# Will this change to a Trainium2 kernel pass its check?

The kernel runs 3 model parts in a row (granite350, mixerl, yuan) on the 8 cores of one Trainium2 chip. It is written with Tile and Bass and kept as a source tree under src/, which a build step joins into one file. The check builds it, runs it in the instruction-level simulator with the race detector on, and compares the outputs with a reference. The source before the change passes.

## The change

~~~diff
--- a/src/granite350/attention.py
+++ b/src/granite350/attention.py
@@ -16,15 +16,16 @@
     for t, zeros in zip(scores.ORDER, (0, 5, 3, 4)):
         scores.unit(S, nc, k, 0, t)
         warm.keep(S, nc, k, 6, zeros)
-    S.pe.wait(*st.ready[1][0])
+    for q in range(2):
+        S.pe.wait(*st.ready[q][0])
     scores.rows(S, nc, k, 0)
     nothing = lambda: None
     for kv in range(4):
         u = [lambda t=t: scores.unit(S, nc, k, kv + 1, t) for t in scores.ORDER]
         rows = lambda: scores.rows(S, nc, k, kv + 1)
         between = [
-            [nothing, u[0], lambda: project(S, nc, k), u[1], lambda: (u[2](), u[3]()), rows],
-            [nothing, lambda: turn(S, nc, k), u[0], u[1], lambda: (u[2](), u[3]()), rows],
+            [nothing, u[0], u[1], lambda: (u[2](), u[3]()), lambda: project(S, nc, k), rows],
+            [nothing, nothing, lambda: turn(S, nc, k), u[0], u[1], lambda: (u[2](), u[3](), rows())],
             [nothing, u[0], u[1], u[2], u[3], rows],
             [nothing, lambda: flip(S, nc, k, 0), nothing, nothing, nothing, nothing],
         ][kv]
--- a/src/granite350/front.py
+++ b/src/granite350/front.py
@@ -15,7 +15,7 @@
     S.dve.mark(nc.vector.memset(m.kT[64:128], 0.0))
     S.pe.wait(S.pool, ident)
     S.pe.wait(S.dve, zeros)
-    warm.keep(S, nc, k, 5, 16)
+    warm.keep(S, nc, k, 5, 8)
     S.dve.settle(nc.vector.tensor_copy(c.cols[:, 0:16], c.gains[0][:]))
     ss = norms.square_sum(S, nc, m.junk0[:], m.x[:], k.ss1)
     S.pool.wait(S.act, ss)
@@ -34,6 +34,7 @@
     for h in range(2):
         S.pe.wait(S.dve, flipped[h])
         done = accumulate(S, nc, ar.bank(2)[:, 0:256], [(m.hT[:, i, :], w[:, i, :]) for i in range(4 * h, 4 * h + 4)], first=h == 0, last=h == 1)
+    warm.keep(S, nc, k, 5, 20)
     S.dve.wait(S.pe, done)
     S.dve.wait(S.pool, r1)
     a, b = m.rope_a[:, 0:256], m.rope_b[:, 0:256]
--- a/src/granite350/keys.py
+++ b/src/granite350/keys.py
@@ -6,14 +6,16 @@
     srcs = [m.kall[:, b, 128 * kp : 128 * kp + 128] for b in range(8)]
     t = transpose.blocks(S, nc, c.ident, [bank[:, 128 * b : 128 * b + 128] for b in range(8)], srcs)
     marks = []
-    for q, (line, copy) in enumerate(((S.act, nc.scalar.copy), (S.dve, nc.vector.tensor_copy))):
+    for q, (line, copy) in enumerate(((S.dve, nc.vector.tensor_copy), (S.act, nc.scalar.copy))):
         line.wait(S.pe, t)
         dst = m.kT[0:64, 2 * kp + q].rearrange("p b t -> p (b t)")
         marks.append((line, line.mark(copy(dst, bank[64 * q : 64 * q + 64, :]))))
     return marks
 def values(S, nc, k):
-    m = k.g
-    done = S.pool.mark(nc.gpsimd.tensor_copy(m.vx[:, :, :, 0:64], m.vall[:].rearrange("p j (k e) -> p j k e", k=4)))
+    m, done = k.g, []
+    for kp in range(2):
+        src = m.vall[:, :, 128 * kp : 128 * kp + 128].rearrange("p j (k e) -> p j k e", k=2)
+        done += [S.pool.mark(nc.gpsimd.tensor_copy(m.vx[:, :, 2 * kp : 2 * kp + 2, 0:64], src))] * 2
     S.leave(S.pool, m.vx, m.vall)
     return done
 
--- a/src/granite350/order.py
+++ b/src/granite350/order.py
@@ -8,15 +8,15 @@
     own = [(nc.sync, tile, k.sems[n], [(tile[:], src[:].unsqueeze(0).broadcast_to((128, 128)))]) for n, (tile, src) in k.rows.items()]
     x, cos, sin = (front.own_rows(k, n, t) for n, t in (("x", g.x), ("cos", k.cos), ("sin", k.sin)))
     rows_to_all = dict(repeat="R (j i) f -> S (i R) j f", sizes={"i": 16})
-    k.stream.batch(gains[0], x, "w_k", cos, sin, "w_v")
+    k.stream.batch(gains[0], x, "w_k", cos, sin, "w_q0")
     with k.beats.section("granite_front") as S:
         front.run(S, nc, k)
     ex.send(g.kall[:], g.kr[:], **rows_to_all)
+    k.stream.batch("w_q1", sent=(g.kr,))
     with k.beats.section("granite_query") as S:
         query.run(S, nc, k)
     ex.send(g.vall[:], g.v[:], **rows_to_all)
-    k.stream.batch("w_q1", sent=(g.kr, g.v))
-    k.stream.batch("w_o1", gains[1], rows, *own, "y_in1", behind=(g.kall, g.vall))
+    k.stream.batch("w_o1", gains[1], rows, *own, "y_in1", behind=(g.kall, g.vall), sent=(g.v,))
     with k.beats.section("granite_own") as S:
         attention.run(S, nc, k)
         mixout.run(S, nc, k)
--- a/src/granite350/probs.py
+++ b/src/granite350/probs.py
@@ -36,7 +36,7 @@
     m, st = k.g, k.attn
     q = len(PACKS) * kv + i
     out = context(k, kv)
-    S.pe.wait(S.pool, st.vx_ready)
+    S.pe.wait(S.pool, st.vx_ready[kv])
     S.pe.wait(S.act, st.exp_done[q])
     for b, at, n in spans(PACKS[i]):
         for t in range(4 - n, 4):
--- a/src/granite350/query.py
+++ b/src/granite350/query.py
@@ -7,11 +7,11 @@
     S.pool.settle(nc.gpsimd.memset(m.kT[64:65], 1.0))
     S.leave(S.pool, m.kT)
     S.dve.wait(S.pe, project(S, nc, k, 0, 0))
+    warm.keep(S, nc, k, 5, 4)
     w_v = k.stream.tiles["w_v"]
     S.act.wait(S.pe, accumulate(S, nc, ar.bank(3)[:, 0:256], [(m.hT[:, i, :], w_v[:, i, :]) for i in range(8)]))
     S.act.mark(nc.scalar.activation(m.v[:], ar.bank(3)[:, 0:256], ACT.Copy, scale=k.r1))
     S.leave(S.act, m.v)
-    warm.keep(S, nc, k, 5, 6)
     S.dve.settle(products(nc, k, 0, 0))
     ready = (S.dve, S.dve.mark(combine(nc.vector, k, 0)))
     for kv in range(2):
~~~

## Review

The diff reorders batches in order.py: w_q0 replaces w_v in the first batch, w_q1 moves before the query section, and w_v vanishes from the listing. This look opens order.py, named in the diff, to ask which names the stream batches and sends carry before the change and in what order the sections run.

~~~text
$ cat -n src/granite350/order.py | sed -n '1,60p'
1	from src.granite350 import attention, front, mixout, mlp, query
2	from src.results import blank
3	from src.yuan import fold
4	def run(k):
5	    nc, g, c, ex = k.nc, k.g, k.consts, k.ex
6	    gains = [(eng, c.gains[i], k.sems[n], list(c.gain_loads(2 * i, 2 * i + 2))) for i, (eng, n) in enumerate(((nc.scalar, "gains"), (nc.sync, "late")))]
7	    rows = (nc.sync, c.raw, k.sems["rows"], list(c.row_loads()))
8	    own = [(nc.sync, tile, k.sems[n], [(tile[:], src[:].unsqueeze(0).broadcast_to((128, 128)))]) for n, (tile, src) in k.rows.items()]
9	    x, cos, sin = (front.own_rows(k, n, t) for n, t in (("x", g.x), ("cos", k.cos), ("sin", k.sin)))
10	    rows_to_all = dict(repeat="R (j i) f -> S (i R) j f", sizes={"i": 16})
11	    k.stream.batch(gains[0], x, "w_k", cos, sin, "w_v")
12	    with k.beats.section("granite_front") as S:
13	        front.run(S, nc, k)
14	    ex.send(g.kall[:], g.kr[:], **rows_to_all)
15	    with k.beats.section("granite_query") as S:
16	        query.run(S, nc, k)
17	    ex.send(g.vall[:], g.v[:], **rows_to_all)
18	    k.stream.batch("w_q1", sent=(g.kr, g.v))
19	    k.stream.batch("w_o1", gains[1], rows, *own, "y_in1", behind=(g.kall, g.vall))
20	    with k.beats.section("granite_own") as S:
21	        attention.run(S, nc, k)
22	        mixout.run(S, nc, k)
23	        mlp.own(S, nc, k)
24	    ex.pair(g.xr[:], g.xo[:])
25	    k.stream.batch("y_in4", behind=(g.xr,), sent=(g.xo,))
26	    with k.beats.section("blank") as S:
27	        blank(S, nc, k)
28	    with k.beats.section("granite_other") as S:
29	        mlp.carry(k)
30	        S.act.wait(S.dve, c.turn_rows(S, nc, k.arena.bank(3)))
31	        mlp.hidden(S, nc, k, 1, lambda: fold.run(S, nc, k, (0, 1)))
32	        mlp.down(S, nc, k, lambda: fold.run(S, nc, k, (2, 3)))
33	    k.stream.batch("y_in7")
34	    ex.pair(g.got[:], g.part[:])
35	    with k.beats.section("granite_output") as S:
36	        mlp.output(S, nc, k)
~~~

Lines 11, 18 and 19 of order.py show the batches around the first sections, which open at lines 12, 15 and 20; after the change w_v is named in no batch there although query.py reads k.stream.tiles of w_v. This look follows the names batch, w_v, w_q0 and w_q1 over src/ to ask where the stream defines a batch and which file adds the weights.

~~~text
$ grep -rnE 'def batch|w_v|w_q0|w_q1|w_q\b|w_o1|w_k\b|stream *=|class Stream|vx_ready|import arena|class Arena' src
src/common/arena.py:9:class Arena:
src/common/stream.py:4:class Stream:
src/common/stream.py:11:    def batch(self, *items, behind=(), sent=()):
src/setup.py:31:    k.stream = Stream(ar, tc)
src/granite350/query.py:10:    w_v = k.stream.tiles["w_v"]
src/granite350/query.py:11:    S.act.wait(S.pe, accumulate(S, nc, ar.bank(3)[:, 0:256], [(m.hT[:, i, :], w_v[:, i, :]) for i in range(8)]))
src/granite350/query.py:19:    S.leave(S.pe, m.hT, m.qr, k.consts.ident, k.consts.zeros, *ar.pairs, k.stream.tiles["w_q0"], w_v)
src/granite350/query.py:28:    wq = k.stream.tiles[f"w_q{n}"]
src/granite350/probs.py:39:    S.pe.wait(S.pool, st.vx_ready)
src/granite350/order.py:11:    k.stream.batch(gains[0], x, "w_k", cos, sin, "w_v")
src/granite350/order.py:18:    k.stream.batch("w_q1", sent=(g.kr, g.v))
src/granite350/order.py:19:    k.stream.batch("w_o1", gains[1], rows, *own, "y_in1", behind=(g.kall, g.vall))
src/granite350/front.py:33:    w = k.stream.tiles["w_k"]
src/granite350/plan.py:49:        parts = [(rows("w_q", h, slice(512 * n, 512 * n + 512)), lambda t, h=h: t[:, 4 * h : 4 * h + 4, :]) for h in range(2)]
src/granite350/plan.py:50:        stream.add(f"w_q{n}", [128, 8, 512], parts)
src/granite350/plan.py:51:    narrow("w_k")
src/granite350/plan.py:53:    narrow("w_v")
src/granite350/attention.py:6:        self.ready, self.vx_ready, self.packs = {}, 0, 0
src/granite350/attention.py:15:    st.vx_ready = keys.values(S, nc, k)
src/granite350/attention.py:33:    S.leave(S.pe, m.hT, k.stream.tiles["w_q1"], m.kall, m.kT, m.qT, m.mrow, m.vx, m.qr, m.mixN, c.ident, c.mask, c.maskT, c.zeros, *m.p)
src/build.py:3:The modules import each other as usual, by full path: "from src.common.arena import place", "from src.common import arena".
~~~

The grep answered that Stream and batch are defined in src/common/stream.py at lines 4 and 11, and that plan.py adds the weights. This look reads stream.py to ask how a batch name is expanded, on which queues, where each weight tile is placed, and how sent and behind order loads.

~~~text
$ cat -n src/common/stream.py | sed -n '1,60p'
1	from src.common.arena import SLOT, SLOTS
2	from src.common.types import BF
3	RINGS = 16
4	class Stream:
5	    def __init__(self, arena, tc):
6	        self.tc, self.nc, self.arena, self.n, self.batches = tc, tc.nc, arena, 0, 0
7	        self.sems = [tc.alloc_semaphore(f"ring{i}") for i in range(RINGS)]
8	        self.plan, self.tiles = [], {}
9	    def add(self, name, shape, parts, slot=None):
10	        self.plan.append((name, shape, parts, len(self.plan) % SLOTS if slot is None else slot))
11	    def batch(self, *items, behind=(), sent=()):
12	        self.batches += 1
13	        done = {}
14	        with self.tc.tile_critical(name=f"stream{self.batches}", done=done):
15	            for nop, buffers in ((self.nc.sync.keepalive_nop, behind), (self.nc.sync.clobber_nop, sent)):
16	                if buffers:
17	                    nop([self.nc.sync.lower_ap(b[:]) for b in buffers])
18	            for item in items:
19	                for eng, tile, sem, copies in self._upto(item) if isinstance(item, str) else [item]:
20	                    for out, src in copies:
21	                        eng.dma_start(out=out, in_=src).then_inc(sem, 16)
22	                    done.setdefault((sem, 16 * len(copies)), []).extend([tile[:], *(b[:] for b in (*behind, *sent))])
23	                    behind = sent = ()
24	    def place(self, n):
25	        name, shape, parts, slot = self.plan[n]
26	        if name not in self.tiles:
27	            self.tiles[name] = self.arena.place(name, shape, BF, SLOT * slot)
28	        return self.tiles[name]
29	    def _upto(self, last):
30	        name = None
31	        while name != last:
32	            name, shape, parts, slot = self.plan[self.n]
33	            tile = self.place(self.n)
34	            yield self.nc.sync, tile, self.sems[self.n % RINGS], [(part(tile), src) for src, part in parts]
35	            self.n += 1
~~~

The grep answered that plan.py lines 49 to 53 add w_q, w_k and w_v to the stream. This look reads plan.py to ask in which order the weights are added and what memory the tiles k.g such as kr, kall, v and kT are given.

~~~text
$ cat -n src/granite350/plan.py | sed -n '1,75p'
1	from types import SimpleNamespace
2	from src.common.arena import RECV
3	from src.common.types import BF, F32
4	ORDER = "(h p k) -> p h k"
5	def tensors(ar):
6	    def at(cell, name, shape, dtype=BF, at=0):
7	        return ar.cell(cell, "g_" + name, shape, dtype, at)
8	    return SimpleNamespace(
9	        x=at("x", "x", [128, 1024]),
10	        y0=at("y0", "y0", [128, 1024]),
11	        hT=at("hT", "hT", [128, 8, 128]),
12	        rope_a=at("rope_a", "rope_a", [128, 1024], F32),
13	        rope_b=at("rope_b", "rope_b", [128, 1024], F32),
14	        kr=at("kr", "kr", [128, 256]),
15	        v=at("v", "v", [128, 256]),
16	        qr=at("qr", "qr", [128, 1024]),
17	        vx=at("vx", "vx", [128, 8, 4, 65]),
18	        kT=at("kT", "kT", [128, 4, 8, 128]),
19	        qT=at("qT", "qT", [128, 4, 8, 4, 16]),
20	        p=[at("p", f"p{i}", [128, 512], at=1024 * i) for i in range(4)],
21	        mixT=at("mixT", "mixT", [128, 2, 4, 128]),
22	        mixN=at("mixN", "mixN", [128, 2, 4, 2, 64]),
23	        small=at("small", "small", [128, 64], F32),
24	        mrow=at("small", "mrow", [128, 16], at=256),
25	        junk0=at("mixT", "junk0", [128, 1024]),
26	        x1=at("rope_a", "x1", [128, 1024], F32),
27	        hidT=at("rope_b", "hidT", [128, 4, 4, 128]),
28	        x1b=at("qr", "x1b", [128, 1024]),
29	        xs=at("xs", "xs", [128, 1024]),
30	        xo=at("xo", "xo", [128, 1026]),
31	        sg=[at("p", f"sg{i}", [128, 512], F32, 2048 * i) for i in range(2)],
32	        hid=[at("mixN", f"hid{i}", [128, 512], at=1024 * i) for i in range(2)],
33	        junk=at("qT", "junk", [128, 1024]),
34	        part=at("part", "part", [128, 1024]),
35	        xr=ar.place("g_xr", [128, 1026], BF, RECV + 22592),
36	        got=ar.place("g_got", [128, 1024], BF, RECV + 16448),
37	        kall=ar.place("g_kall", [128, 8, 256], BF, RECV),
38	        vall=ar.place("g_vall", [128, 8, 256], BF, RECV + 4096),
39	    )
40	def tile(x, t):
41	    return x.rearrange("p (h c k) -> p h k c", h=2, k=4)[:, t // 4, t % 4, :]
42	def loads(stream, w):
43	    def rows(name, h, cols=slice(0, 1024)):
44	        return w[name].rearrange("(h p k) n -> p h k n", h=2, k=4)[:, h, :, cols]
45	    def narrow(name):
46	        part = (w[name].rearrange("(h p k) n -> p h (k n)", h=2, k=4), lambda t: t[:].rearrange("p (h k) n -> p h (k n)", h=2))
47	        stream.add(name, [128, 8, 256], [part])
48	    def queries(n):
49	        parts = [(rows("w_q", h, slice(512 * n, 512 * n + 512)), lambda t, h=h: t[:, 4 * h : 4 * h + 4, :]) for h in range(2)]
50	        stream.add(f"w_q{n}", [128, 8, 512], parts)
51	    narrow("w_k")
52	    queries(0)
53	    narrow("w_v")
54	    queries(1)
55	    wo = w["w_o"].rearrange("(kp kv g e) n -> kp kv e g n", kp=2, kv=2, g=4)
56	    for kp in range(2):
57	        stream.add(f"w_o{kp}", [128, 4, 1024], [(wo[kp, kv], lambda t, kv=kv: t[64 * kv : 64 * kv + 64]) for kv in range(2)])
58	    for name in ("w_gate", "w_up"):
59	        for h in range(2):
60	            stream.add(f"{name}{h}", [128, 4, 1024], [(rows(name, h), lambda t: t[:])])
61	    down = w["w_down"].rearrange("(f p k) n -> f p k n", f=2, k=4)
62	    for f in range(2):
63	        stream.add(f"w_down{f}", [128, 4, 1024], [(down[f], lambda t: t[:])])
~~~

The grep answered that the arena class begins at src/common/arena.py line 9, and stream lines use it through setup.py line 31. This look reads arena.py to ask how tiles get addresses, and which may share bytes.

~~~text
$ cat -n src/common/arena.py | sed -n '1,70p'
1	from src.common.types import F32, U8
2	SLOT, SLOTS = 8192, 13
3	RING, CONST, RECV, WORK = 0, 106496, 110592, 163328
4	END = 212832
5	CELLS = dict(
6	    x=2048, y0=2048, hT=2048, rope_a=4096, rope_b=4096, kr=512, v=512, qr=2048, vx=4160, kT=8192, qT=4096, p=4096,
7	    mixT=2048, mixN=2048, small=512, small2=512, xs=2080, xo=2080, part=2048,
8	)
9	class Arena:
10	    def __init__(self, nc, stack):
11	        self.nc = nc
12	        self.base = -(-nc.sbuf_base // 32) * 32
13	        stack.enter_context(nc.sbuf_tensor("arena", [128, END], U8))
14	        at, self.cells = WORK, {}
15	        for name, size in CELLS.items():
16	            self.cells[name] = (at, at + size)
17	            at += size
18	        assert at <= END, at
19	        self.pairs = [nc.alloc_psum_tensor(f"pair{i}", [128, 1024], F32) for i in range(4)]
20	    def place(self, name, shape, dtype, offset):
21	        return self.nc.alloc_sbuf_tensor_at(name, list(shape), dtype, offset=self.base + offset)
22	    def cell(self, cell, name, shape, dtype, at=0, wide=False):
23	        a, b = self.cells[cell]
24	        size = 4 if dtype == F32 else 2
25	        for d in shape[1:]:
26	            size *= d
27	        assert wide or a + at + size <= b, (name, at, size)
28	        return self.place(name, shape, dtype, a + at)
29	    def bank(self, i):
30	        return self.pairs[i // 2][:, 512 * (i % 2) : 512 * (i % 2) + 512]
31	class Region:
32	    def __init__(self, arena, start, end):
33	        self.arena, self.at, self.end = arena, start, end
34	    def __call__(self, name, shape, dtype, size):
35	        n = size
36	        for d in shape[1:]:
37	            n *= d
38	        t = self.arena.place(name, shape, dtype, self.at)
39	        self.at += -(-n // 32) * 32
40	        assert self.at <= self.end, (name, self.at, self.end)
41	        return t
~~~

Lines 24 to 35 of stream.py and 51 to 63 of plan.py show that a batch loads planned weights in order, up to the named one, so batch w_q1 would carry w_v and w_q1; SLOT positions taken by default repeat after 13 (stream.py line 10, arena.py line 2). Open hazards: those slots' previous tenants, waits on the send of kr, the split vx mark, and the swapped kT copies. This look reads attention.py: which marks order the kT and vx readers?

~~~text
$ cat -n src/granite350/attention.py | sed -n '1,75p'
1	from src.common import transpose, warm
2	from src.common.types import ACT, BF
3	from src.granite350 import keys, probs, query, scores
4	class State:
5	    def __init__(self):
6	        self.ready, self.vx_ready, self.packs = {}, 0, 0
7	        self.max_done, self.rows_done, self.exp_done, self.values_done = {}, {}, {}, {}
8	        self.normed, self.bank_free, self.mix_ready = {}, {}, {}
9	def run(S, nc, k):
10	    m, c, ar = k.g, k.consts, k.arena
11	    k.attn = st = State()
12	    for q, mark in enumerate(keys.turn(S, nc, k, 0, 4)):
13	        st.ready[q] = [mark]
14	    warm.keep(S, nc, k, 6, 6)
15	    st.vx_ready = keys.values(S, nc, k)
16	    for t, zeros in zip(scores.ORDER, (0, 5, 3, 4)):
17	        scores.unit(S, nc, k, 0, t)
18	        warm.keep(S, nc, k, 6, zeros)
19	    S.pe.wait(*st.ready[1][0])
20	    scores.rows(S, nc, k, 0)
21	    nothing = lambda: None
22	    for kv in range(4):
23	        u = [lambda t=t: scores.unit(S, nc, k, kv + 1, t) for t in scores.ORDER]
24	        rows = lambda: scores.rows(S, nc, k, kv + 1)
25	        between = [
26	            [nothing, u[0], lambda: project(S, nc, k), u[1], lambda: (u[2](), u[3]()), rows],
27	            [nothing, lambda: turn(S, nc, k), u[0], u[1], lambda: (u[2](), u[3]()), rows],
28	            [nothing, u[0], u[1], u[2], u[3], rows],
29	            [nothing, lambda: flip(S, nc, k, 0), nothing, nothing, nothing, nothing],
30	        ][kv]
31	        probs.head(S, nc, k, kv, between)
32	    nc.scalar.preload_act_table(ACT.Silu)
33	    S.leave(S.pe, m.hT, k.stream.tiles["w_q1"], m.kall, m.kT, m.qT, m.mrow, m.vx, m.qr, m.mixN, c.ident, c.mask, c.maskT, c.zeros, *m.p)
34	    S.leave(S.act, m.kT, m.qT, *m.p)
35	    S.leave(S.dve, m.kT, m.qT, m.mrow, m.mixN, m.mixT, m.small, m.rope_a, m.rope_b, k.cos, k.sin)
36	    S.leave(S.pool, m.qr, m.rope_a, m.rope_b)
37	def project(S, nc, k):
38	    st = k.attn
39	    st.bank_free[1], st.rotated = query.second(S, nc, k, 7)
40	def turn(S, nc, k):
41	    st = k.attn
42	    S.pe.wait(S.dve, st.max_done[7])
43	    marks = keys.turn(S, nc, k, 1, 0)
44	    marks += [query.turn(S, nc, k, kv, kv, st.rotated) for kv in (2, 3)]
45	    st.ready[2] = st.ready[3] = marks
46	def flip(S, nc, k, kp):
47	    m, c, st = k.g, k.consts, k.attn
48	    S.pe.wait(S.dve, st.max_done[15])
49	    S.pe.wait(S.dve, st.normed[2 * kp + 1])
50	    marks = []
51	    for half, (line, copy) in enumerate(((S.act, nc.scalar.copy), (S.dve, nc.vector.tensor_copy))):
52	        bank = k.arena.bank(2 * kp + half).bitcast(BF)
53	        srcs = [m.mixN[:, kp, t].rearrange("p a e -> p (a e)") for t in (2 * half, 2 * half + 1)]
54	        line.wait(S.pe, transpose.blocks(S, nc, c.ident, [bank[:, 0:128], bank[:, 128:256]], srcs))
55	        src = bank[:, 0:256].rearrange("p (j g i) -> p g j i", j=4, g=4)
56	        out = m.mixT[:, kp].rearrange("p g (j i) -> p g j i", j=8)[:, :, 4 * half : 4 * half + 4, :]
57	        marks.append((line, line.mark(copy(out, src))))
58	    st.mix_ready[kp] = marks
~~~

Unless add is given a slot, stream.py line 10 takes it from the count of earlier plan entries, which those lines did not show. This look follows add, leave, keepalive_nop, clobber_nop and section over src/ to ask which entries precede w_k and where sections, sends and waits are defined.

~~~text
$ grep -rnE '\.add\(|\.batch\(|def (leave|wait|mark|settle|section|send|pair|keep|run|accumulate|blocks|place)\b|_nop|loads\(' src
src/schedule.py:6:def run(tc, ins, outs):
src/common/transpose.py:1:def blocks(S, nc, ident, out, sources):
src/common/warm.py:1:def keep(S, nc, k, bank, count):
src/common/section.py:4:    def mark(self, inst):
src/common/section.py:8:    def settle(self, inst):
src/common/section.py:11:    def wait(self, line, n):
src/common/section.py:29:    def leave(self, line, *tensors):
src/common/section.py:36:    def section(self, name):
src/common/reduce.py:2:def run(S, nc, ident, bank, parts, residual, out):
src/common/arena.py:20:    def place(self, name, shape, dtype, offset):
src/common/stream.py:15:            for nop, buffers in ((self.nc.sync.keepalive_nop, behind), (self.nc.sync.clobber_nop, sent)):
src/common/stream.py:24:    def place(self, n):
src/common/consts.py:25:    def gain_loads(self, a, b):
src/common/consts.py:28:    def row_loads(self):
src/common/matmul.py:1:def accumulate(S, nc, out, pairs, first=True, last=True):
src/common/exchange.py:8:    def send(self, out, src, **pattern):
src/common/exchange.py:18:    def pair(self, out, src):
src/setup.py:32:    granite_plan.loads(k.stream, k.w)
src/setup.py:34:    mixer_plan.loads(k.stream, mw, "m_tok", "m_up")
src/setup.py:36:    mixer_plan.loads(k.stream, mw, "m_down")
src/granite350/query.py:5:def run(S, nc, k):
src/granite350/order.py:4:def run(k):
src/granite350/order.py:6:    gains = [(eng, c.gains[i], k.sems[n], list(c.gain_loads(2 * i, 2 * i + 2))) for i, (eng, n) in enumerate(((nc.scalar, "gains"), (nc.sync, "late")))]
src/granite350/order.py:7:    rows = (nc.sync, c.raw, k.sems["rows"], list(c.row_loads()))
src/granite350/order.py:11:    k.stream.batch(gains[0], x, "w_k", cos, sin, "w_v")
src/granite350/order.py:18:    k.stream.batch("w_q1", sent=(g.kr, g.v))
src/granite350/order.py:19:    k.stream.batch("w_o1", gains[1], rows, *own, "y_in1", behind=(g.kall, g.vall))
src/granite350/order.py:25:    k.stream.batch("y_in4", behind=(g.xr,), sent=(g.xo,))
src/granite350/order.py:33:    k.stream.batch("y_in7")
src/granite350/front.py:10:def run(S, nc, k):
src/granite350/mixout.py:6:def run(S, nc, k):
src/granite350/plan.py:42:def loads(stream, w):
src/granite350/plan.py:47:        stream.add(name, [128, 8, 256], [part])
src/granite350/plan.py:50:        stream.add(f"w_q{n}", [128, 8, 512], parts)
src/granite350/plan.py:57:        stream.add(f"w_o{kp}", [128, 4, 1024], [(wo[kp, kv], lambda t, kv=kv: t[64 * kv : 64 * kv + 64]) for kv in range(2)])
src/granite350/plan.py:60:            stream.add(f"{name}{h}", [128, 4, 1024], [(rows(name, h), lambda t: t[:])])
src/granite350/plan.py:63:        stream.add(f"w_down{f}", [128, 4, 1024], [(down[f], lambda t: t[:])])
src/granite350/attention.py:9:def run(S, nc, k):
src/build.py:29:            out.add(n.name)
src/build.py:36:                out.add(n.id)
(62 lines in all)
~~~

The grep did not show who precedes w_k, but named section.py, and setup.py line 32 for the loads. Attention.py lines 26, 39, 43 show project, which the diff places after all four units of head 1, using bank 7, and turn, still ahead of the units of head 2, using banks from 0. The hazard is a PSUM bank shared by project and a score unit. This look reads query.py: which banks and waits do second, run and turn use?

~~~text
$ cat -n src/granite350/query.py | sed -n '1,70p'
1	from src.common import transpose, warm
2	from src.common.matmul import accumulate
3	from src.common.types import ACT, BF
4	from src.granite350 import rope
5	def run(S, nc, k):
6	    m, ar = k.g, k.arena
7	    S.pool.settle(nc.gpsimd.memset(m.kT[64:65], 1.0))
8	    S.leave(S.pool, m.kT)
9	    S.dve.wait(S.pe, project(S, nc, k, 0, 0))
10	    w_v = k.stream.tiles["w_v"]
11	    S.act.wait(S.pe, accumulate(S, nc, ar.bank(3)[:, 0:256], [(m.hT[:, i, :], w_v[:, i, :]) for i in range(8)]))
12	    S.act.mark(nc.scalar.activation(m.v[:], ar.bank(3)[:, 0:256], ACT.Copy, scale=k.r1))
13	    S.leave(S.act, m.v)
14	    warm.keep(S, nc, k, 5, 6)
15	    S.dve.settle(products(nc, k, 0, 0))
16	    ready = (S.dve, S.dve.mark(combine(nc.vector, k, 0)))
17	    for kv in range(2):
18	        turn(S, nc, k, kv, 6 + kv, ready)
19	    S.leave(S.pe, m.hT, m.qr, k.consts.ident, k.consts.zeros, *ar.pairs, k.stream.tiles["w_q0"], w_v)
20	    S.leave(S.dve, m.rope_a, m.rope_b, m.qr, m.qT, m.small, k.cos, k.sin, ar.pairs[0], ar.pairs[3])
21	    S.leave(S.act, m.qT, m.small, ar.pairs[1], ar.pairs[3])
22	def second(S, nc, k, bank):
23	    S.dve.wait(S.pe, project(S, nc, k, 1, bank))
24	    emptied = S.dve, S.dve.mark(products(nc, k, 1, bank))
25	    S.pool.wait(*emptied)
26	    return emptied, (S.pool, S.pool.mark(combine(nc.gpsimd, k, 1)))
27	def project(S, nc, k, n, bank):
28	    wq = k.stream.tiles[f"w_q{n}"]
29	    return accumulate(S, nc, k.arena.bank(bank), [(k.g.hT[:, i, :], wq[:, i, :]) for i in range(8)])
30	def products(nc, k, n, bank):
31	    half = slice(512 * n, 512 * n + 512)
32	    return rope.products(nc, k, k.arena.bank(bank), k.g.rope_a[:, half], k.g.rope_b[:, half])
33	def combine(eng, k, n):
34	    half = slice(512 * n, 512 * n + 512)
35	    return rope.combine(eng, k.g.qr[:, half], k.g.rope_a[:, half], k.g.rope_b[:, half])
36	def turn(S, nc, k, kv, bank, ready):
37	    m, c = k.g, k.consts
38	    line, copy = ((S.act, nc.scalar.copy), (S.dve, nc.vector.tensor_copy))[kv % 2]
39	    bank = k.arena.bank(bank).bitcast(BF)
40	    S.pe.wait(*ready)
41	    srcs = [m.qr[:, 256 * kv + 64 * g : 256 * kv + 64 * g + 64] for g in range(4)]
42	    t = transpose.blocks(S, nc, c.ident, [bank[0:64, 128 * g : 128 * g + 128] for g in range(4)], srcs)
43	    line.wait(S.pe, t)
44	    src = bank[0:64, 0:512].rearrange("p (g j i) -> p g j i", g=4, i=16)
45	    return line, line.mark(copy(m.qT[0:64, kv].rearrange("p j g i -> p g j i"), src))
~~~

Query.py lines 22 to 35, with attention.py line 39, show that second projects into bank 7, then waits for products; the lines show no wait by the tensor engine for that bank to be empty. The diff now runs this after units 2 and 3. This look reads scores.py, used by attention.py line 17, to ask which banks unit and rows write and what they wait on.

~~~text
$ cat -n src/granite350/scores.py | sed -n '1,60p'
1	from src.common.types import ALU, AX
2	ORDER = (3, 2, 1, 0)
3	def unit(S, nc, k, kv, t):
4	    m, c, st = k.g, k.consts, k.attn
5	    u, turn = 4 * kv + t, 4 * kv + ORDER.index(t)
6	    pair, n = k.arena.pairs[turn % 2], 256 * (t + 1)
7	    S.pe.wait(S.dve, st.max_done.get(turn - 2, 0))
8	    for mark in st.ready[kv]:
9	        S.pe.wait(*mark)
10	    lhsT = m.qT[:, kv, 2 * t : 2 * t + 2].rearrange("p j g i -> p (j g i)")
11	    keys = m.kT[:, kv].rearrange("p b t -> p (b t)")
12	    for a in range(0, n, 512):
13	        b = min(a + 512, n)
14	        nc.tensor.matmul(pair[:, a:b], lhsT=lhsT, rhs=keys[:, a:b], start=True, stop=b < n)
15	    diag = pair[:, 256 * t : n]
16	    last = nc.tensor.matmul(diag, lhsT=c.ident[:], rhs=c.mask[:].rearrange("p b t -> p (b t)"), start=False, stop=True)
17	    S.dve.wait(S.pe, S.pe.mark(last))
18	    inst = nc.vector.tensor_reduce(m.mrow[:, u : u + 1], pair[:, 0:n], axis=AX.X, op=ALU.max, negate=True)
19	    st.max_done[turn] = S.dve.mark(inst)
20	def rows(S, nc, k, kv):
21	    m, c, st = k.g, k.consts, k.attn
22	    out = k.arena.bank(6 + kv % 2)[0:1, :]
23	    S.pe.wait(*st.bank_free.get(kv, (S.dve, 0)))
24	    S.pe.wait(S.dve, st.max_done[4 * kv + 3])
25	    for t in range(4):
26	        u = 4 * kv + t
27	        last = nc.tensor.matmul(out[:, 128 * t : 128 * t + 128], lhsT=m.mrow[:, u : u + 1], rhs=c.ident[:], start=True, stop=True)
28	    S.act.wait(S.pe, S.pe.mark(last))
29	    st.rows_done[kv] = S.act.mark(nc.scalar.copy(m.qT[64:65, kv].rearrange("p j g i -> p (j g i)"), out))
~~~

Scores.py lines 6 and 22 answer that unit writes pairs 0 and 1 and rows writes bank 6 or 7, with bank_free waited for at line 23, so project's bank 7 meets no unit. Open: who in probs.head writes banks 6, 7 or 0 to 3 at each step. This look reads probs.py, changed by the diff, for banks and waits.

~~~text
$ cat -n src/granite350/probs.py | sed -n '1,75p'
1	from src.common.types import ACT, ALU
2	from src.granite350 import config as C
3	PACKS = ((0,), (1,), (2, 6), (3, 7), (4, 5))
4	def spans(pack):
5	    at = 0
6	    for b in pack:
7	        yield b, at, 4 - b // 2
8	        at += 128 * (4 - b // 2)
9	def head(S, nc, k, kv, between):
10	    st = k.attn
11	    S.pe.wait(S.act, st.rows_done[kv])
12	    for i, pack in enumerate(PACKS):
13	        between[i]()
14	        _scores(S, nc, k, kv, pack)
15	        if i:
16	            _values(S, nc, k, kv, i - 1)
17	    between[-1]()
18	    _values(S, nc, k, kv, len(PACKS) - 1)
19	    _normalize(S, nc, k, kv)
20	def _scores(S, nc, k, kv, pack):
21	    m, c, st = k.g, k.consts, k.attn
22	    q = st.packs
23	    bank = k.arena.bank(4 + q % 2)
24	    S.pe.wait(S.act, st.exp_done.get(q - 2, 0))
25	    for b, at, n in spans(pack):
26	        rhs = m.qT[:, kv, 2 * (b // 2) :].rearrange("p j g i -> p (j g i)")
27	        nc.tensor.matmul(bank[:, at : at + 128 * n], lhsT=m.kT[:, kv, b, :], rhs=rhs, start=True, stop=False)
28	        last = nc.tensor.matmul(bank[:, at : at + 128], lhsT=c.ident[:], rhs=c.maskT[:, b % 2, :], start=False, stop=True)
29	    S.act.wait(S.pe, S.pe.mark(last))
30	    S.act.wait(S.pe, st.values_done.get(q - 4, 0))
31	    st.exp_done[q] = S.act.mark(nc.scalar.activation(m.p[q % 4][:], bank, ACT.Exp, scale=C.SCORE_SCALE))
32	    st.packs += 1
33	def context(k, kv):
34	    return k.arena.bank(6 + kv % 2)[:, 0:260].rearrange("p (t e) -> p t e", t=4)
35	def _values(S, nc, k, kv, i):
36	    m, st = k.g, k.attn
37	    q = len(PACKS) * kv + i
38	    out = context(k, kv)
39	    S.pe.wait(S.pool, st.vx_ready)
40	    S.pe.wait(S.act, st.exp_done[q])
41	    for b, at, n in spans(PACKS[i]):
42	        for t in range(4 - n, 4):
43	            a = at + 128 * (t - 4 + n)
44	            first, end = b + t == 0, i == len(PACKS) - 1 and (b, t) == (5, 3)
45	            last = nc.tensor.matmul(out[:, t, :], lhsT=m.p[q % 4][:, a : a + 128], rhs=m.vx[:, b, kv, :], start=first, stop=end)
46	    st.values_done[q] = S.pe.mark(last)
47	def _normalize(S, nc, k, kv):
48	    m, st = k.g, k.attn
49	    out = context(k, kv)
50	    S.dve.wait(S.pe, st.values_done[len(PACKS) * kv + len(PACKS) - 1])
51	    inv = m.small[:, 48 + 4 * (kv % 2) : 52 + 4 * (kv % 2)]
52	    S.dve.settle(nc.vector.reciprocal(inv, out[:, :, 64]))
53	    mul = nc.vector.tensor_tensor(m.mixN[:, kv // 2, :, kv % 2, :], out[:, :, 0:64], inv.unsqueeze(2).broadcast_to((128, 4, 64)), op=ALU.mult)
54	    st.normed[kv] = S.dve.mark(mul)
55	    st.bank_free[kv + 2] = (S.dve, st.normed[kv])
~~~

Probs.py lines 23 and 34 answer: packs use banks 4 and 5, contexts bank 6 for even heads and 7 for odd ones, none of them in pairs 0 or 1. So turn meets none of these, nor does project's bank 7 during head 0, whose context is in bank 6. Open: section entry, leave and counts behind vx_ready and the new keeps. This look reads section.py: how are mark, wait, leave and semaphores ordered?

~~~text
$ cat -n src/common/section.py | sed -n '1,75p'
1	class Line:
2	    def __init__(self, eng, sem):
3	        self.eng, self.sem, self.n, self.met = eng, sem, 0, {}
4	    def mark(self, inst):
5	        inst.then_inc(self.sem, 1)
6	        self.n += 1
7	        return self.n
8	    def settle(self, inst):
9	        self.wait(self, self.mark(inst))
10	        return self.n
11	    def wait(self, line, n):
12	        if n > self.met.get(line, 0):
13	            self.eng.wait_ge(line.sem, n)
14	            self.met[line] = n
15	class Section:
16	    def __init__(self, tc, sems, name):
17	        self.tc, self.name, self.done = tc, name, {}
18	        nc = tc.nc
19	        self.pe, self.act, self.dve, self.pool = (Line(e, s) for e, s in zip((nc.tensor, nc.scalar, nc.vector, nc.gpsimd), sems))
20	    def __enter__(self):
21	        self.body = self.tc.tile_critical(name=self.name, done=self.done)
22	        self.body.__enter__()
23	        return self
24	    def __exit__(self, *exc):
25	        for line in (self.pe, self.act, self.dve, self.pool):
26	            if line.n:
27	                self.done.setdefault((line.sem, line.n), [])
28	        return self.body.__exit__(*exc)
29	    def leave(self, line, *tensors):
30	        if line.n:
31	            self.done.setdefault((line.sem, line.n), []).extend(t[:] for t in tensors)
32	class Beats:
33	    def __init__(self, tc):
34	        self.tc, self.k = tc, 0
35	        self.sets = [[tc.alloc_semaphore(f"{e}{i}") for e in ("pe", "act", "dve", "pool")] for i in range(2)]
36	    def section(self, name):
37	        self.k += 1
38	        return Section(self.tc, self.sets[self.k % 2], name)
~~~

Section.py lines 4 to 14 and 29 to 31 answer: marks count upward per line, a wait is skipped when the same or a higher count is already met, and leave ties tiles to the count at that point. Open: the w_q1 batch now lies between the two sends, with one nop on nc.sync, for g.kr. This look reads exchange.py, named by the earlier grep: which queue and semaphores do sends use?

~~~text
$ cat -n src/common/exchange.py | sed -n '1,50p'
1	from concourse import mybir
2	from concourse.replica_groups import get_cc_xor_peer_info
3	from src.common.types import ALL, I32
4	class Exchange:
5	    def __init__(self, tc, stack, buffers, count):
6	        self.tc, self.k = tc, 0
7	        self.cc = stack.enter_context(tc.collective(replica_groups=ALL, shared_outs=[b[:] for b in buffers], sems=count))
8	    def send(self, out, src, **pattern):
9	        sem = self._next()
10	        inc = self.cc.remote_dma_broadcast_einops(out, src, remote_sem=sem, **pattern)
11	        self.cc.wait_inc(sem, inc, acquire=[out])
12	    def gather_rows(self, out, src):
13	        src = src[:].bitcast(I32)
14	        out, src = (_flat(t, n) for t, n in ((out[:].bitcast(I32), 2), (src, 1)))
15	        self.send(out, src, repeat="R p f -> S p R f")
16	    def scatter(self, out, src):
17	        self.send(out[:], _flat(src[:], 1), rearrange="R p (S f) -> S p R f")
18	    def pair(self, out, src):
19	        sem = self._next()
20	        for arm in self.tc.SwitchCoreId([mybir.EngineType.Pool], n=128):
21	            peer = get_cc_xor_peer_info(arm.logical % 128, 1)
22	            self.cc.remote_dma(out.bitcast(I32), src.bitcast(I32), remote_sem=sem, pid=peer.peer_pid, routing_id=peer.peer_routing_id, dma_engine_mask=peer.peer_dma_mask)
23	        self.cc.wait_inc(sem, bin(peer.peer_dma_mask).count("1"), acquire=[out])
24	    def gather(self, out, src):
25	        sem = self._next()
26	        for arm in self.tc.SwitchCoreId([mybir.EngineType.Pool], n=128):
27	            core = arm.logical % 128
28	            rank = core % 8
29	            if rank:
30	                peer = get_cc_xor_peer_info(core, rank)
31	                self.cc.remote_dma(out[:, rank - 1, :], src, remote_sem=sem, pid=peer.peer_pid, routing_id=peer.peer_routing_id, dma_engine_mask=peer.peer_dma_mask)
32	            else:
33	                masks = [get_cc_xor_peer_info(core + r, r).peer_dma_mask for r in range(1, 8)]
34	                self.cc.wait_inc(sem, sum(bin(m).count("1") for m in masks), acquire=[out])
35	    def _next(self):
36	        self.k += 1
37	        return self.cc.sems[self.k - 1]
38	def _flat(ap, dims):
39	    names = "abcd"[: len(ap.shape) - 1]
40	    kept, merged = names[: dims - 1], names[dims - 1 :]
41	    return ap.rearrange(f"p {' '.join(names)} -> p {' '.join(kept)} ({' '.join(merged)})") if len(merged) > 1 else ap
~~~

Exchange.py lines 8 to 11 and 35 to 37 answer: each send takes its own semaphore and acquires its output; those lines do not name its queue. Still open: the bodies of warm.py, keys.py and front.py beyond the hunks, and the inner ordering of tile_critical and the nops.

## Verdict

1. Loads: w_v moves into the w_q1 batch, before the query section. plan.py 51-54 keeps the order w_k, w_q0, w_v, w_q1, so stream.py 31-35 leaves slots and ring semaphores unchanged. query.py 10 finds w_v placed. Its load now follows the nop on g.kr; front precedes it and the printed order has no wait back to query. exchange.py 9 gives each send its own semaphore. The send's queue was not read; a deadlock there is unlikely.
2. PSUM: units write pairs 0 and 1 (scores.py 6), packs banks 4-5 and contexts banks 6-7 (probs.py 23, 34). project uses bank 7 before rows(1), which waits for bank_free[1] (scores.py 23). turn waits for max_done[7], and units of heads 2 and 3 wait for all its marks (attention.py 42-45, scores.py 8).
3. kT: the copies swap engines, but marks carry their line. Units wait for ready[kv], and PE waits for both marks of bank 4 before packs.
4. vx: the first pool mark covers heads 0-1, the second heads 2-3; vx_ready[kv] matches probs.py 45. The later copy writes other heads' columns. The weightiest risk is the detector merging strided ranges; attention.py 51-57 already writes interleaved mixT halves from two engines, so it likely compares exactly.
5. Warm matmuls: bank 5 stays on PE, in order; their operands in warm.py were not read, likely ident and zeros. This stays open with small weight.
6. Likely result: passes.

Forecast: passes.

## The check

~~~text
tile_stack_granite350_mixerl_yuan.py: 42 modules, 1350 lines
Relative error of output 0 in the simulator: 1.542e-03
Relative error of output 1 in the simulator: 3.785e-03
Relative error of output 2 in the simulator: 4.892e-03
1 passed
~~~

## What the pass rests on

The check answered that the changed kernel passes. Moving project behind unit 7 puts its products after max_done[7] on the vector engine, so line 24 of scores.py no longer covers bank 7 for rows(1); line 23 does. This look, following rope.products from query.py line 32, asks which engine reads the bank there, and who else sets bank_free.

~~~text
$ grep -rnE 'def products|def combine|bank_free|st\.rotated|nc\.vector\.tensor_tensor|return .*tensor_tensor|eng\.tensor_tensor' src/granite350
src/granite350/query.py:30:def products(nc, k, n, bank):
src/granite350/query.py:33:def combine(eng, k, n):
src/granite350/probs.py:53:    mul = nc.vector.tensor_tensor(m.mixN[:, kv // 2, :, kv % 2, :], out[:, :, 0:64], inv.unsqueeze(2).broadcast_to((128, 4, 64)), op=ALU.mult)
src/granite350/probs.py:55:    st.bank_free[kv + 2] = (S.dve, st.normed[kv])
src/granite350/mlp.py:98:        last = nc.vector.tensor_tensor(m.y0[:, half], m.got[:, half], m.x1[:, half], op=ALU.add)
src/granite350/front.py:30:        flipped.append(S.dve.mark(nc.vector.tensor_tensor(m.hT[:, 4 * h : 4 * h + 4, :], src, gain, op=ALU.mult)))
src/granite350/rope.py:2:def products(nc, k, psum, a, b):
src/granite350/rope.py:10:def combine(eng, out, a, b):
src/granite350/mixout.py:36:        k.x1T_ready.append(S.dve.mark(nc.vector.tensor_tensor(turned[:, 4 * n : 4 * n + 4, :], src, gain, op=ALU.mult)))
src/granite350/attention.py:8:        self.normed, self.bank_free, self.mix_ready = {}, {}, {}
src/granite350/attention.py:40:    st.bank_free[1], st.rotated = query.second(S, nc, k, 7)
src/granite350/attention.py:45:    marks += [query.turn(S, nc, k, kv, kv, st.rotated) for kv in (2, 3)]
src/granite350/scores.py:23:    S.pe.wait(*st.bank_free.get(kv, (S.dve, 0)))
~~~

The grep answered that bank_free is set at attention.py line 40 and probs.py line 55 and read at scores.py line 23; the engine of products was not shown, only that it begins at rope.py line 2. This look reads rope.py to ask which engine reads the PSUM argument and in how many instructions.

~~~text
$ cat -n src/granite350/rope.py | sed -n '1,20p'
1	from src.common.types import ALU
2	def products(nc, k, psum, a, b):
3	    n = psum.shape[1] // 32
4	    v = psum.rearrange("p (h e) -> p h e", e=32)
5	    for out, table in ((a, k.cos), (b, k.sin)):
6	        last = nc.vector.scalar_tensor_tensor(
7	            out.rearrange("p (h e) -> p h e", e=32), v, k.r1, table[:].unsqueeze(1).broadcast_to((128, n, 32)), op0=ALU.mult, op1=ALU.mult
8	        )
9	    return last
10	def combine(eng, out, a, b):
11	    o, a, b = (t.rearrange("p (h two e) -> p h two e", two=2, e=32) for t in (out, a, b))
12	    eng.tensor_sub(o[:, :, 0, :], a[:, :, 0, :], b[:, :, 1, :])
13	    return eng.tensor_add(o[:, :, 1, :], a[:, :, 1, :], b[:, :, 0, :])
~~~

Rope.py lines 5 to 8 answer that the vector engine reads bank 7 in two instructions. After project the tensor engine's code asks for scalar marks and the pool's first vx mark, which was already met, and rows(1) itself waits for max_done[7]; all these marks are set ahead of products in program order. Does the run still pass when rows(1) alone loses the bank_free wait of scores.py line 23?

The wait on bank_free[1] in scores.py line 23 keeps rows(1) from writing partition 0 of bank 7 until the two vector instructions of rope.products have read the second query projection there. Before the change, project stood ahead of units 2 and 3, so max_done[7], later on the same vector line, covered that read as well. Now project follows unit 7, so max_done[7] lies before products and only raises a smaller count. Without the wait, the tensor engine can overwrite bank 7 while it is read, which the race detector should name a data race.

~~~diff
--- a/src/granite350/scores.py
+++ b/src/granite350/scores.py
@@ -20,7 +20,8 @@
 def rows(S, nc, k, kv):
     m, c, st = k.g, k.consts, k.attn
     out = k.arena.bank(6 + kv % 2)[0:1, :]
-    S.pe.wait(*st.bank_free.get(kv, (S.dve, 0)))
+    if kv != 1:
+        S.pe.wait(*st.bank_free.get(kv, (S.dve, 0)))
     S.pe.wait(S.dve, st.max_done[4 * kv + 3])
     for t in range(4):
         u = 4 * kv + t
~~~

The race detector should stop the run on PSUM bank 7, between the tensor engine's matmul of rows(1) in scores.py line 27 or 28 and the vector engine's scalar_tensor_tensor in rope.py line 6.

~~~text
tile_stack_granite350_mixerl_yuan.py: 42 modules, 1351 lines
E   concourse.bass_interp.WorkerRaceCondition: Worker process crashed during simulation: 1 (exit code 1), 2 (exit code 1), 3 (exit code 1), 4 (exit code 1), 5 (exit code 1), 6 (exit code 1), 7 (exit code 1), 8 (exit code 1)
E   Worker 1 raised bass_rust.PsumBankConflict: PSUM bank conflict (core 0): DVE READ(pair3) and the earlier PE WRITE(pair3) both use PSUM bank 7, partitions 0-31, and nothing orders them: the earlier instruction is PE instruction #171 and engine DVE is only synchronized with PE instructions through #159. Two engines may not access one 2048-byte PSUM bank within the same 32-partition quadrant at the same time, reads included and whether or not their bytes overlap (here partitions 0-0 on PE and 0-127 on DVE): the bank is one single-ported RAM per partition and the hardware does not arbitrate. On trn2 the NEFF runs to completion and NRT reports TRAINIUM_NC_ERROR_TYPE_PSUM_COLLISION (NRT_EXEC_COMPLETED_WITH_ERR, code 1004), a colliding read can return corrupted data and a colliding Activation or DVE write is mostly dropped; measured for every pairing of a PE write, an Activation read or write and a DVE read or write in one block, clean across quadrants and across banks. Order the two with a semaphore wait, or put them on different banks. (neuron-cc's scheduler fences such pairs, in a pa
E   Prior Instruction I-600 :  PE Matmult out=[dt.float32@pair3_set+896:[[1024, 1], [1, 128]]] in=[dt.bfloat16@timed_kernel/ident_188_set:[[128, 128], [1, 128]], dt.bfloat16@timed_kernel/g_mrow_116_set+7:[[16, 128], [1, 1]]] start_tensor_calc=True stop_tensor_calc=True tile_size=(128, 32) tile_position=(0, 0)  update:S[pe1]++1 layer=timed_kernel
E   Current Instruction I-580 : DVE TensorScalarPtr wait:S[pe1]>=23 out=[dt.float32@timed_kernel/g_rope_a_101_set+512:[[1024, 128], [1, 512]]] in=[dt.float32@pair3_set+512:[[1024, 128], [1, 512]], dt.float32@timed_kernel/g_small_115_set+1:[[64, 128], [1, 1]], dt.bfloat16@timed_kernel/cos_199_set:[[32, 128], [0, 16], [1, 32]]] op0=AluOpType.mult reverse0=False op1=AluOpType.mult reverse1=False apply_transpose=False is_tensor_scalar_addr=False is_scalar_tensor_tensor=True is_tensor_tensor_scan=False negate_second_output=False  layer=timed_kernel
E   Prior WRITE AP: PhysicalAccessPattern(ap=[[1024, 1], [1, 128]], offset=896, dtype=dt.float32, dynamic_ap_info=None, memref='pair3', memsetref='pair3_set', shape_register=None, bass_ap=None)
E   Current READ AP: PhysicalAccessPattern(ap=[[1024, 128], [1, 512]], offset=512, dtype=dt.float32, dynamic_ap_info=None, memref='pair3', memsetref='pair3_set', shape_register=None, bass_ap=None)
E   Prior Instruction Traceback:
E     File "test_sim_stack_granite350_mixerl_yuan.py", line 1161, in test_tile_stack_granite350_mixerl_yuan
E       _rtest()
E     File "test_sim_stack_granite350_mixerl_yuan.py", line 867, in test_tile_stack_granite350_mixerl_yuan
E       _ret = tile_stack_granite350_mixerl_yuan_kernel(tc, ins, outs)
E     File "src/main.py:11, in tile_stack_granite350_mixerl_yuan_kernel
E       schedule__run(tc, ins, outs)
E     File "src/schedule.py:9, in schedule__run
E       granite350_order__run(k)
E     File "src/granite350/order.py:21, in granite350_order__run
E       granite350_attention__run(S, nc, k)
E     File "src/granite350/attention.py:32, in granite350_attention__run
E       granite350_probs__head(S, nc, k, kv, between)
E     File "src/granite350/probs.py:17, in granite350_probs__head
E       between[-1]()
E     File "src/granite350/attention.py:25, in <lambda>
E       rows = lambda: granite350_scores__rows(S, nc, k, kv + 1)
E     File "src/granite350/scores.py:28, in granite350_scores__rows
E       last = nc.tensor.matmul(out[:, 128 * t : 128 * t + 128], lhsT=m.mrow[:, u : u + 1], rhs=c.ident[:], start=True, stop=True)
E   Current Instruction Traceback:
E     File "test_sim_stack_granite350_mixerl_yuan.py", line 1161, in test_tile_stack_granite350_mixerl_yuan
E       _rtest()
E     File "test_sim_stack_granite350_mixerl_yuan.py", line 867, in test_tile_stack_granite350_mixerl_yuan
E       _ret = tile_stack_granite350_mixerl_yuan_kernel(tc, ins, outs)
E     File "src/main.py:11, in tile_stack_granite350_mixerl_yuan_kernel
E       schedule__run(tc, ins, outs)
E     File "src/schedule.py:9, in schedule__run
E       granite350_order__run(k)
E     File "src/granite350/order.py:21, in granite350_order__run
E       granite350_attention__run(S, nc, k)
E     File "src/granite350/attention.py:32, in granite350_attention__run
E       granite350_probs__head(S, nc, k, kv, between)
E     File "src/granite350/probs.py:13, in granite350_probs__head
E       between[i]()
...
E       return granite350_rope__products(nc, k, k.arena.bank(bank), k.g.rope_a[:, half], k.g.rope_b[:, half])
E     File "src/granite350/rope.py:6, in granite350_rope__products
E       last = nc.vector.scalar_tensor_tensor(
E   (The other workers' errors are in this exception's `raised`, and on stderr.)
1 failed
~~~

## Why

In the changed attention.py, project follows all four units of head 1, so the two vector reads of PSUM bank 7 in rope.products come after max_done[7] on the vector line. The wait on bank_free[1] in scores.py line 23 holds the matmuls of rows(1) back until those reads are done. The changed kernel passed. With only that wait removed, it failed with WorkerRaceCondition: worker 1's PsumBankConflict named the matmul of rows(1) and the read at rope.py line 6, on bank 7. The runs do not isolate the moved weight loads, the split vx mark, the swapped kT copies or the warm matmuls.

In these versions, rows(1) held where it waited for a vector count reached after the products' reads of bank 7, and failed where its latest vector count, max_done[7], came before them.

Read before the verdict: src/granite350/order.py:1-60, src/common/stream.py:1-60, src/granite350/plan.py:1-75, src/common/arena.py:1-70, src/granite350/attention.py:1-75, src/granite350/query.py:1-70, src/granite350/scores.py:1-60, src/granite350/probs.py:1-75, src/common/section.py:1-75, src/common/exchange.py:1-50.
